# Will this change to a Trainium2 kernel pass its check?

The kernel runs 3 model parts in a row (olmo, olmoed, whisper) on the 8 cores of one Trainium2 chip. It is written with Tile and Bass and kept as a source tree under src/, which a build step joins into one file. The check builds it, runs it in the instruction-level simulator with the race detector on, and compares the outputs with a reference. The source before the change passes.

## The change

~~~diff
--- a/src/olmo/stages.py
+++ b/src/olmo/stages.py
@@ -131,7 +131,7 @@
     down_units(k, 1, (6, 7), copies(k, "ADAD"))
     return k.ex.let_go(*(t[0:1, 0:1] for t in k.part[0]))
 def first_rows(k, next_x):
-    k.fill.emit(4)
+    k.fill.emit(5)
     square_rows(k, fold_partials(k, 0, 1), 0)
     own_sums(k, 0, 0)
     own_rows(k, 0)
--- a/src/olmoed/down.py
+++ b/src/olmoed/down.py
@@ -36,14 +36,14 @@
         copy(out=k.y[:, HALF * n : HALF * (n + 1)], in_=ps_y[n][:])
 def last_expert_by_token(k):
     nc, s = k.nc, slice(CAP * (XC - 1), CAP * XC)
-    rows = k.tile("last_rows", [128, 4, 128], area="tail")
+    rows = k.tile("last_rows", [128, 4, 128], area="tail", at=0)
     blocks = [k.hid_all[:, TEAM - 1, 128 * i + s.start : 128 * (i + 1)] for i in range(4)]
     transposed(k, rows[s], k.turn([128, 4, 128], BF)[s], blocks, nc.vector.tensor_copy)
     yield
     ps = k.turn([128, 4, T])
     for i in range(4):
         nc.tensor.matmul(ps[:, i], lhsT=rows[s, i], rhs=k.put[s, TEAM - 1], start=True, stop=True)
-    out = k.tile("last_by_token", [128, 4, T], area="tail")
+    out = k.tile("last_by_token", [128, 4, T], area="tail", at=1)
     nc.scalar.copy(out=out[:], in_=ps[:])
     yield out
 def expert_rows(k, ps, r, x, i):
--- a/src/olmoed/experts.py
+++ b/src/olmoed/experts.py
@@ -21,7 +21,7 @@
 def token_rms(k):
     nc = k.nc
     k.tile("rstd2", [T, 1], F32, "slots")
-    sum_squares(k, k.rstd2[:], k.x2, k.tile("sq_junk2", [T, D], area="tail")[:])
+    sum_squares(k, k.rstd2[:], k.x2, k.tile("sq_junk2", [T, D], area="tail", at=0)[:])
     inv_rms(k, k.rstd2[:], k.rstd2[:], EPS, 1.0 / D)
     nc.scalar.preload_act_table_set("silu_and_others")
     nc.scalar.copy(out=k.tile("x2_cols", [T, DT], area="cols")[:], in_=k.x2[:, of_member(k, DT, TEAM)])
--- a/src/olmoed/loads.py
+++ b/src/olmoed/loads.py
@@ -30,9 +30,10 @@
         loads += block_loads(k, tiles, src, *GATE_UP_AT[name, c][e], 4)
         k.w |= {(name, e, 2 * c + h): getattr(k, t) for h, t in enumerate(tiles)}
     return loads
-def down_loads(k):
+def down_loads(k, xs):
     loads = []
-    for x, (area, at) in enumerate(DOWN_AT):
+    for x in xs:
+        area, at = DOWN_AT[x]
         src = by_partition(k.ins["w_down"][x])
         n = 4 if x < XT - 1 else 2
         for i in range(0, 4, n):
@@ -52,7 +53,8 @@
 def attention_loads(k):
     return [x for n in ("w_q", "w_k", "w_v") for x in head_loads(k, n)] + out_loads(k)
 def expert_loads(k):
-    return gate_up_loads(k, 0, "w_gate") + gate_up_loads(k, 0, "w_up") + gate_up_loads(k, 1, "w_gate", (0, 1))
+    loads = gate_up_loads(k, 0, "w_gate") + gate_up_loads(k, 0, "w_up") + gate_up_loads(k, 1, "w_gate", (0, 1))
+    return loads[:13], loads[13:]
 def late_expert_loads(k):
     return gate_up_loads(k, 1, "w_gate", (2, 3)) + gate_up_loads(k, 1, "w_up")
 
--- a/src/olmoed/plan.py
+++ b/src/olmoed/plan.py
@@ -13,10 +13,11 @@
     "xT": Span("turn", 0, 4),
     "junk": Span("turn", 12, 4),
     "rows": Span("turn", 20, 4),
-    "hidden": Span("turn", 0, 12, over=("xT",)),
-    "over_a": Span("turn", 12, over=("junk", "rows")),
+    "hidden": Span("turn", 0, 8, over=("xT",)),
+    "over_a": Span("mid", 0, 20, over=("mid", "early")),
     "over_c": Span("turn", 0, 12, over=("xT", "hidden")),
-    "tail": Span("turn", 12, over=("junk", "rows", "over_a")),
+    "tail": Span("turn", 8, 4, over=("over_c", "hidden")),
+    "turn": Span("turn", 12, over=("junk", "rows")),
     "x": Span("rest", 0, 4),
     "slots": Span("rest", 22.5, 3.5),
     "out": Span("rest", 26, 4),
@@ -30,7 +31,7 @@
     ("w_gate", 1): (("mid", 16), ("mid", 24), ("high", 0), ("high", 8)),
     ("w_up", 1): (("high", 16), ("high", 24), ("mid", 0), ("mid", 8)),
 }
-DOWN_AT = [("low", 4 * x) for x in range(16)]
+DOWN_AT = [("turn", 4 * x) for x in range(5)] + [("low", 4 * x) for x in range(11)]
 TURN = (0, 1, 2, 3, 4)
 BANK = {"warm": 5, "sums0": 6, "sums1": 7}
 def receive(k, before):
--- a/src/olmoed/stages.py
+++ b/src/olmoed/stages.py
@@ -3,7 +3,7 @@
 from src.olmoed.attention import (
     attend, norm_factors, raw_scores, rotation_tables, row_sum, send_row_sums, turn_heads, value_rows,
 )
-from src.olmoed.config import DC, F, T
+from src.olmoed.config import DC, F, T, XT
 from src.olmoed.constants import own_tokens, spread_expert_gain, spread_gates, spread_input_gain
 from src.olmoed.experts import exchange_hidden, gate_up_half, gather_tokens, hidden, token_rms
 from src.olmoed.loads import down_loads
@@ -36,13 +36,14 @@
     keep_warm(k, 8, "warm")
     attend(k)
 def partial_rows(k):
-    send_partial_rows(k)
+    return send_partial_rows(k)
+def routing(k):
     spread_gates(k)
     spread_expert_gain(k)
     assign_slots(k)
     slots_on_partitions(k)
     count_tokens(k)
-    keep_warm(k, 12, "warm")
+    keep_warm(k, 6, "warm")
 def finished_rows(k):
     send_residual_rows(k)
 def experts(k):
@@ -52,7 +53,7 @@
     k.ps_g, k.ps_u = k.turn([128, F]), k.turn([128, F])
     k.ps_last = [k.turn([128, F // 2]) for _ in range(2)]
     gate_up_half(k, 0)
-    k.stream(down_loads(k))
+    k.stream(down_loads(k, range(5, XT)))
     slot_scales(k)
     gate_up_half(k, 1, wait=WAIT_UP)
     hidden(k)
--- a/src/schedule.py
+++ b/src/schedule.py
@@ -14,32 +14,38 @@
 from src.whisper import plan as whisper_plan
 from src.whisper import stages as whisper_stages
 from src.whisper.config import T as TEXT
+from src.whisper.masks import masks_on_pool
 def run(olmo, olmoed, whisper):
     olmoed.tile("x", [P, D], area="x")
-    run_olmo(olmo, olmoed)
+    run_olmo(olmo, olmoed, whisper)
     run_olmoed(olmo, olmoed, whisper)
     run_whisper(olmo, olmoed, whisper)
-def run_olmo(olmo, olmoed):
+def run_olmo(olmo, olmoed, whisper):
     with olmo.ex.phase(olmo_plan.PHASE, [*olmo_plan.PHASE.tiles(olmo), olmoed.x]):
         olmo_stages.start(olmo)
         olmo_stages.queries_keys_values(olmo)
         olmo_stages.attention(olmo)
         olmo_stages.output_projection(olmo)
         olmoed_constants(olmoed)
-        olmoed.stream([olmoed_loads.small_load(olmoed), *olmoed_loads.attention_loads(olmoed)])
+        heads = olmoed_loads.attention_loads(olmoed)
+        olmoed.stream([olmoed_loads.small_load(olmoed), *heads[:4]])
         olmo_stages.hidden(olmo)
-        loads = olmoed_loads.expert_loads(olmoed)
-        olmoed.stream(loads[:3])
-        olmo_stages.first_sums(olmo)
+        sent = olmo_stages.first_sums(olmo)
+        olmoed.stream(heads[4:6], behind=sent)
         sent = olmo_stages.first_rows(olmo, olmoed.x)
-        olmoed.stream(loads[3:], behind=sent)
+        early, late = olmoed_loads.expert_loads(olmoed)
+        olmoed.stream(heads[6:] + early, behind=sent)
         olmoed_plan.receive(olmoed, olmo)
         olmoed_stages.prepare(olmoed)
         olmoed_stages.attention(olmoed)
-        olmoed_stages.partial_rows(olmoed)
+        sent = olmoed_stages.partial_rows(olmoed)
+        olmoed.stream(late, behind=sent)
+        olmoed_stages.routing(olmoed)
         olmoed.stream(olmoed_loads.late_expert_loads(olmoed))
         olmoed_stages.finished_rows(olmoed)
         olmo_stages.last_rows(olmo)
+        olmoed.stream(olmoed_loads.down_loads(olmoed, range(5)))
+        masks_on_pool(whisper)
         olmoed_stages.experts(olmoed)
 def run_olmoed(olmo, olmoed, whisper):
     overflow(olmoed)
@@ -55,11 +61,12 @@
         *_, first = add_halves(olmoed, olmoed.halves, whisper.x, range(3), slice(0, TEXT))
         whisper.stream(whisper_loads.input_loads(whisper), behind=first)
         sums_to_rank0(olmoed, olmoed.y, olmoed.halves, TEXT)
-    add_halves(olmoed, olmoed.halves, whisper.x, (3,), slice(0, TEXT))
-    add_halves(olmoed, olmoed.halves, whisper.x, range(4), slice(TEXT, P))
 def run_whisper(olmo, olmoed, whisper):
     with whisper.ex.phase(whisper_plan.PHASE, whisper_stages.receive_buffers(whisper)):
-        whisper_stages.self_attention_half(whisper)
+        hT = whisper_stages.first_norm(whisper)
+        add_halves(olmoed, olmoed.halves, whisper.x, (3,), slice(0, TEXT))
+        add_halves(olmoed, olmoed.halves, whisper.x, range(4), slice(TEXT, P))
+        whisper_stages.self_attention_half(whisper, hT)
         whisper_stages.cross_attention_half(whisper)
         whisper_stages.last_norm(whisper)
         stores = [
--- a/src/whisper/stages.py
+++ b/src/whisper/stages.py
@@ -6,7 +6,7 @@
 from src.whisper.cross_kv import CrossKV
 from src.whisper.layernorm import ln_gathered, ln_input
 from src.whisper.loads import down_loads, query_loads, value_loads
-from src.whisper.masks import build_perm, copy_x_own, fills_on_pool, finish_masks, masks_on_pool
+from src.whisper.masks import build_perm, copy_x_own, fills_on_pool, finish_masks
 from src.whisper.mlp import mlp
 from src.whisper.plan import PHASE, PLAN
 from src.whisper.self_attn import project_qkv, self_attention, self_output
@@ -21,18 +21,19 @@
     return shared
 def prepare(k):
     k.maps("gates")
-    masks_on_pool(k)
     vector_tiles(k)
     k.side = Side(k, "const")
     build_perm(k)
     finish_masks(k)
 def start(k):
     k.fill = Fill()
+    k.gb_a = gain_bias_evac(k, "a", gain_bias_rows(k, "a", "k0"))[0]
     keep_warm(k, PLAN["warm0"], "S1")
-    k.gb_a = gain_bias_evac(k, "a", gain_bias_rows(k, "a", "k0"))[0]
-def self_attention_half(k):
+def first_norm(k):
     hT = ln_input(k)
     copy_x_own(k)
+    return hT
+def self_attention_half(k, hT):
     fills_on_pool(k)
     k.kv = CrossKV(k)
     keep_warm(k, PLAN["warm_a"], "S1")
~~~

## Review

The diff moves areas of olmoed in src/olmoed/plan.py: tail, over_a, hidden and a new turn area, and places five down weights in turn. This read opens that plan from the hunk. Which byte ranges do the areas hold, and which areas is each one declared to lie over?

~~~text
$ cat -n src/olmoed/plan.py | sed -n '1,75p'
1	from src.common.arena import Span
2	from src.common.exchange import Phase
3	from src.common.isa import CORES
4	from src.olmo.plan import flat
5	from src.olmoed.config import DT, F, T, TEAM
6	AREAS = {
7	    "low": Span("low"),
8	    "mid": Span("mid"),
9	    "attn": Span("high"),
10	    "high": Span("high", over=("attn",)),
11	    "const": Span("const", 5.75, 2.25),
12	    "early": Span("mid", 0, 16, over=("mid",)),
13	    "xT": Span("turn", 0, 4),
14	    "junk": Span("turn", 12, 4),
15	    "rows": Span("turn", 20, 4),
16	    "hidden": Span("turn", 0, 12, over=("xT",)),
17	    "over_a": Span("turn", 12, over=("junk", "rows")),
18	    "over_c": Span("turn", 0, 12, over=("xT", "hidden")),
19	    "tail": Span("turn", 12, over=("junk", "rows", "over_a")),
20	    "x": Span("rest", 0, 4),
21	    "slots": Span("rest", 22.5, 3.5),
22	    "out": Span("rest", 26, 4),
23	    "over_b": Span("rest", 26, 12.75, over=("out",)),
24	    "late": Span("rest", 26, 12.75, over=("out", "over_b")),
25	    "cols": Span("rest", 38.75, 1),
26	}
27	GATE_UP_AT = {
28	    ("w_gate", 0): [("low", 8 * e) for e in range(4)],
29	    ("w_up", 0): [("low", 32 + 8 * e) for e in range(4)],
30	    ("w_gate", 1): (("mid", 16), ("mid", 24), ("high", 0), ("high", 8)),
31	    ("w_up", 1): (("high", 16), ("high", 24), ("mid", 0), ("mid", 8)),
32	}
33	DOWN_AT = [("low", 4 * x) for x in range(16)]
34	TURN = (0, 1, 2, 3, 4)
35	BANK = {"warm": 5, "sums0": 6, "sums1": 7}
36	def receive(k, before):
37	    k.st_every = before.ssq_all[0 : 2 * CORES]
38	    k.parts, k.x2, k.x2_tile = flat(before.y_all1), flat(before.y_all0), before.y_all0
39	    k.hid_all = k.parts.rearrange("p (r f) -> p r f", r=TEAM)
40	OVERFLOW = Phase("over_c", {"over_every": ([128, CORES, F],)}, sets=("over",))
41	SUMS = Phase("hidden", {"halves": ([T, CORES, DT],)}, sets=("y", "y_rest"))
~~~

The ranges: turn 0 to 12 now holds xT, hidden at 0 to 8, over_c and the tail at 8 to 12; the new turn area starts at 12, and SUMS puts halves in hidden. This grep follows the area names from src/olmoed/plan.py. Which tiles and Spans in src use them?

~~~text
$ grep -rnE 'area ?= ?"|area=|Span\(|"(over_a|over_b|over_c|tail|hidden|early|late|junk|rows|turn)"' src
src/olmoed/stages.py:18:    k.tile("st", [T, 2], F32, "early")
src/olmoed/down.py:10:    dns = [k.tile(f"dn{n}", [128, DT], area="late") for n in range(2)]
src/olmoed/down.py:34:    k.tile("y", [T, DT], area="late")
src/olmoed/down.py:39:    rows = k.tile("last_rows", [128, 4, 128], area="tail")
src/olmoed/down.py:46:    out = k.tile("last_by_token", [128, 4, T], area="tail")
src/olmoed/experts.py:10:    k.hT = [k.tile(f"hT{n}", [128, 4, XC * CAP], area="late") for n in range(4)]
src/olmoed/experts.py:24:    sum_squares(k, k.rstd2[:], k.x2, k.tile("sq_junk2", [T, D], area="tail")[:])
src/olmoed/experts.py:27:    nc.scalar.copy(out=k.tile("x2_cols", [T, DT], area="cols")[:], in_=k.x2[:, of_member(k, DT, TEAM)])
src/olmoed/experts.py:46:    act, hid = k.tile("act", [128, F], F32, "late"), k.tile("hid", [128, F], area="late")
src/olmoed/experts.py:54:    k.tile("hidT", [128, 4, 128], area="late")
src/olmoed/experts.py:60:    k.ex.to_team(k.hid_all, src, "hidden", TEAM)
src/olmoed/routing.py:6:    mask = k.tile("mask", [T, n], area="early")
src/olmoed/routing.py:13:    take = k.tile("take_all", [T, n, CAP], area="early")
src/olmoed/routing.py:16:    nc.vector.tensor_copy(out=k.tile("take", [T, XC * CAP], area="slots")[:], in_=own)
src/olmoed/routing.py:20:    put, blocks = k.tile("put", [128, TEAM, T], area="slots"), [flat[:, r * 128 : (r + 1) * 128] for r in range(TEAM)]
src/olmoed/routing.py:24:    mask = k.tile("count_mask", [16, 8 * X], area="early")
src/olmoed/routing.py:30:    count = k.tile("count", [1, X], F32, "early")
src/olmoed/overflow.py:12:    k.tile("over", [T, DT], area="slots")
src/olmoed/overflow.py:20:    stage = [k.tile(f"over_w{i}", [128, 8, F], area="over_a") for i in range(2)]
src/olmoed/overflow.py:21:    team = k.tile("over_team", [128, TEAM, 4, T], area="over_a")
src/olmoed/overflow.py:39:    hT = k.tile("over_hT", [128, KT, T], area="over_b")
src/olmoed/overflow.py:45:    rstd = k.tile("over_rstd", [T, 1], F32, "over_b")
src/olmoed/overflow.py:46:    sum_squares(k, rstd[:], k.x2, k.tile("over_junk", [T, D], area="over_b")[:])
src/olmoed/overflow.py:48:    gate = k.tile("over_gate", [T, XC], F32, "over_b")
src/olmoed/overflow.py:62:    act, hid = k.tile("over_act", [T, F], F32, "over_b"), k.tile("over_hid", [T, F], area="over_b")
src/olmoed/overflow.py:67:    hidT = k.tile("over_hidT", [128, 4, T], area="over_b")
src/olmoed/constants.py:8:    diagonal(g, k.tile("half_ident", [128, 128], area="const")[:], 0.5)
src/olmoed/constants.py:9:    triangle(g, k.tile("before", [128, 128], area="const")[:], 1.0, 0.0, lower=False, strict=True)
src/olmoed/constants.py:16:    g.memset(k.tile("rowsel", [128, TR, STEP], area="const")[:], 0.0)
src/olmoed/constants.py:18:    g.memset(k.tile("own", [128, TR, STEP], area="const")[:], 0.0)
src/olmoed/constants.py:32:    every = k.tile("gates_all", [T, X], F32, "early")
src/olmoed/plan.py:7:    "low": Span("low"),
src/olmoed/plan.py:8:    "mid": Span("mid"),
src/olmoed/plan.py:9:    "attn": Span("high"),
src/olmoed/plan.py:10:    "high": Span("high", over=("attn",)),
src/olmoed/plan.py:11:    "const": Span("const", 5.75, 2.25),
src/olmoed/plan.py:12:    "early": Span("mid", 0, 16, over=("mid",)),
src/olmoed/plan.py:13:    "xT": Span("turn", 0, 4),
src/olmoed/plan.py:14:    "junk": Span("turn", 12, 4),
src/olmoed/plan.py:15:    "rows": Span("turn", 20, 4),
(172 lines in all)
~~~

The plan lines show the areas but not the order of use. This read opens src/schedule.py, which the diff reorders. In what order do the phases, loads and additions of the old version stand, and where does whisper's phase open relative to add_halves?

~~~text
$ cat -n src/schedule.py | sed -n '1,80p'
1	from src.common.handover import add_halves, store, store_slots, sums_to_all, sums_to_rank0
2	from src.common.isa import P
3	from src.common.order import follow
4	from src.olmo import plan as olmo_plan
5	from src.olmo import stages as olmo_stages
6	from src.olmo.config import D
7	from src.olmoed import loads as olmoed_loads
8	from src.olmoed import plan as olmoed_plan
9	from src.olmoed import stages as olmoed_stages
10	from src.olmoed.constants import constants as olmoed_constants
11	from src.olmoed.down import down
12	from src.olmoed.overflow import overflow
13	from src.whisper import loads as whisper_loads
14	from src.whisper import plan as whisper_plan
15	from src.whisper import stages as whisper_stages
16	from src.whisper.config import T as TEXT
17	def run(olmo, olmoed, whisper):
18	    olmoed.tile("x", [P, D], area="x")
19	    run_olmo(olmo, olmoed)
20	    run_olmoed(olmo, olmoed, whisper)
21	    run_whisper(olmo, olmoed, whisper)
22	def run_olmo(olmo, olmoed):
23	    with olmo.ex.phase(olmo_plan.PHASE, [*olmo_plan.PHASE.tiles(olmo), olmoed.x]):
24	        olmo_stages.start(olmo)
25	        olmo_stages.queries_keys_values(olmo)
26	        olmo_stages.attention(olmo)
27	        olmo_stages.output_projection(olmo)
28	        olmoed_constants(olmoed)
29	        olmoed.stream([olmoed_loads.small_load(olmoed), *olmoed_loads.attention_loads(olmoed)])
30	        olmo_stages.hidden(olmo)
31	        loads = olmoed_loads.expert_loads(olmoed)
32	        olmoed.stream(loads[:3])
33	        olmo_stages.first_sums(olmo)
34	        sent = olmo_stages.first_rows(olmo, olmoed.x)
35	        olmoed.stream(loads[3:], behind=sent)
36	        olmoed_plan.receive(olmoed, olmo)
37	        olmoed_stages.prepare(olmoed)
38	        olmoed_stages.attention(olmoed)
39	        olmoed_stages.partial_rows(olmoed)
40	        olmoed.stream(olmoed_loads.late_expert_loads(olmoed))
41	        olmoed_stages.finished_rows(olmoed)
42	        olmo_stages.last_rows(olmo)
43	        olmoed_stages.experts(olmoed)
44	def run_olmoed(olmo, olmoed, whisper):
45	    overflow(olmoed)
46	    shared = olmoed_plan.SUMS.tiles(olmoed)
47	    olmoed.nc.gpsimd.memset(olmoed.halves[TEXT:, 1:], 0.0)
48	    with olmoed.ex.phase(olmoed_plan.SUMS, shared):
49	        whisper_stages.prepare(whisper)
50	        whisper.stream(whisper_loads.first_loads(whisper))
51	        down(olmoed)
52	        sums_to_all(olmoed, olmoed.y, olmoed.halves, TEXT)
53	        whisper_stages.start(whisper)
54	        whisper.tile("x", [P, D], area="x")
55	        *_, first = add_halves(olmoed, olmoed.halves, whisper.x, range(3), slice(0, TEXT))
56	        whisper.stream(whisper_loads.input_loads(whisper), behind=first)
57	        sums_to_rank0(olmoed, olmoed.y, olmoed.halves, TEXT)
58	    add_halves(olmoed, olmoed.halves, whisper.x, (3,), slice(0, TEXT))
59	    add_halves(olmoed, olmoed.halves, whisper.x, range(4), slice(TEXT, P))
60	def run_whisper(olmo, olmoed, whisper):
61	    with whisper.ex.phase(whisper_plan.PHASE, whisper_stages.receive_buffers(whisper)):
62	        whisper_stages.self_attention_half(whisper)
63	        whisper_stages.cross_attention_half(whisper)
64	        whisper_stages.last_norm(whisper)
65	        stores = [
66	            store(olmo, olmo.out[0:P, :], olmoed.x[:], whisper.nc.sync),
67	            store_slots(olmo, olmo.out[P:, :], olmo.out_all, whisper.nc.sync),
68	            store(olmoed, olmoed.out[:, :], whisper.x[:], whisper.nc.sync),
69	        ]
70	        follow(whisper.tc, stores[0].ins, whisper.gates["ln_m"], "stores behind an exchange")
71	        whisper_stages.last_product(whisper)
72	    store(whisper, whisper.out[:, :], whisper.recf[:].rearrange("t r c -> t (r c)"), whisper.nc.sync)
~~~

In src/schedule.py lines 58 and 59 read olmoed.halves before whisper's phase at line 61; the diff moves these reads inside that phase. The grep was cut before the whisper Spans. This read opens the whisper plan from line 14 of the schedule. Where do its receive buffers lie relative to turn 0 to 12?

~~~text
$ cat -n src/whisper/plan.py | sed -n '1,70p'
1	from src.common.arena import Span
2	from src.common.exchange import Phase
3	from src.common.isa import F32
4	from src.whisper.config import COLS, GH, HALF, PAD, T
5	AREAS = {
6	    "early": Span("mid", 0, 64),
7	    "later": Span("low"),
8	    "act": Span("turn", 12),
9	    "act_m": Span("turn", 0, 8),
10	    "x": Span("turn", 8, 4),
11	    "const": Span("rest", 4, 4),
12	    "act_c": Span("rest", 8, 14),
13	    "recv": Span("rest", 23.75),
14	}
15	EARLY = ("w_k", "w_v", "w_q", "w_ck", "w_cq", "w_o")
16	BANK = {"k0": 0, "k1": 1, "k2": 2, "t0": 3, "S0": 4, "S0a": 4, "S0b": 5, "S1": 6, "S1a": 6, "S1b": 7}
17	PHASE = Phase(
18	    "recv",
19	    {
20	        **{name: ([128, n * (8 * HALF + PAD)],) for name, n in (("recs_f", 3), ("recmA", 1), ("recmB", 2))},
21	        "rec1": ([T, 8, 86], F32),
22	        "mrec": ([T, GH], F32),
23	        "orec": ([128, GH, HALF],),
24	        "rec2": ([T, 8, 86], F32),
25	        "recd0": ([T, 8, COLS // 2],),
26	        "recd1": ([T, 8, COLS // 2],),
27	        "recf": ([T, 8, COLS],),
28	    },
29	    sets=("mix", "x1", "maxima", "outputs", "mixA", "mixB", "x2", "down0", "down1", "rows"),
30	)
31	PLAN = {
32	    "warm0": 26, "warm_a": 3, "qkvw": 4, "e3w": 14, "e4w": 17, "e5w": 2, "ln_m": 4,
33	    "e1": 14, "e2": 18, "ln_c": 3, "cq": 2, "per_pair": 2,
34	    "rescale_at": 5,
35	    "piece": 1280,
36	    "kv_order": "T00 T01 T10 T11 T20 T21 K00 T30 K01 T31 K02 K03 T40 K04 T41 K05 K06 T50 K07 T51 K08 K09 "
37	                "K10 K11 K12 K13 K14 K15 K16 K17 K18 K19 H0 H2 H4 H6 H8 "
38	                "V00 V01 V10 V11 V20 V21 V30 V31 V40 V41 V50 V51",
39	    "v_evac": "AAADDD",
40	}
~~~

Line 61 of src/schedule.py enters the phase with receive_buffers. This read opens the Phase class imported in src/olmoed/plan.py. What does entering a phase open?

~~~text
$ cat -n src/common/exchange.py | sed -n '1,80p'
1	from contextlib import contextmanager
2	from typing import NamedTuple
3	import concourse.bass as bass
4	from src.common.isa import BF, CHIP, CORES, ENG
5	from src.common.route import ALL_ENGINES, ARMS, PORTS, Core, port_rows
6	GATHER = "R p f -> S p R f"
7	GATHER_ROWS = "R p f -> S (R p) f"
8	class Phase(NamedTuple):
9	    area: str
10	    buffers: dict
11	    sets: tuple
12	    reuse: dict = {}
13	    def tiles(self, k):
14	        return [k.tile(name, shape, *(dtype or (BF,)), area=self.area) for name, (shape, *dtype) in self.buffers.items()]
15	class Exchange:
16	    def __init__(self, tc):
17	        self.tc, self.cc, self.phases = tc, None, 0
18	    @contextmanager
19	    def phase(self, phase, shared):
20	        self.phases += 1
21	        with self.tc.collective(replica_groups=CHIP, shared_outs=[t[:] for t in shared], sems=len(phase.sets)) as self.cc:
22	            self.sems, self.reuse = dict(zip(phase.sets, self.cc.sems)), phase.reuse
23	            self.sent, self.opened, self.arrived, self.counts = {}, {}, {}, {}
24	            yield
25	    def _sem(self, name):
26	        own = self.reuse.get(name, name)
27	        if name not in self.opened:
28	            before = [n for n in self.opened if self.reuse.get(n, n) == own]
29	            between = lambda n: self.opened[n] > self.arrived[before[-1]] and n in self.arrived
30	            assert not before or any(between(n) for n in self.sent if n not in before), f"{name}: semaphore of {before[-1]} in use"
31	            self.opened[name] = len(self.opened) + len(self.arrived)
32	        return self.sems[own]
33	    def _await(self, name, inc, dsts):
34	        sem = self._sem(name)
35	        self.cc.wait_inc(sem, inc, acquire=dsts)
36	        self.arrived[name] = len(self.opened) + len(self.arrived)
37	        self.counts[name] = inc + max((n for other, n in self.counts.items() if self._sem(other) is sem), default=0)
38	    def send(self, dst, src, name, **pattern):
39	        assert name not in self.arrived, f"{name} has arrived"
40	        sem, (incs, dsts) = self._sem(name), self.sent.setdefault(name, ([], []))
41	        incs.append(self.cc.remote_dma_broadcast_einops(dst, src, remote_sem=sem, **pattern))
42	        dsts.append(dst)
43	    def arrive(self, name):
44	        incs, dsts = self.sent[name]
45	        self._await(name, sum(incs), dsts)
46	    def swap(self, dst, src, name, **pattern):
47	        self.send(dst, src, name, **pattern)
48	        self.arrive(name)
49	    def let_go(self, *places):
50	        return [self.tc.nc.gpsimd.tensor_copy(place, place) for place in places][-1]
51	    def gate(self, name):
52	        assert self.phases == 1, "only the first phase starts at 0"
53	        return self._sem(name).sem, self.counts[name]
54	    def _arms(self):
55	        for arm in self.tc.SwitchCoreId(engines=[ENG.Pool], n=ARMS):
56	            yield Core(arm)
57	    def to_rank0(self, slots, name):
58	        sem = self._sem(name)
59	        for core in self._arms():
60	            if core.rank:
61	                to, slot = core.peer(0), slots[:, core.rank, :]
62	                self.cc.remote_dma(slot, slots[:, 0, :], remote_sem=sem, pid=to.pid, routing_id=to.rid, dma_engine_mask=to.mask)
63	            else:
64	                total = sum(core.mask(r, 0).bit_count() for r in range(1, CORES))
65	                self.cc.wait_inc(sem, total, acquire=[slots[:, 1:, :]])
66	    def to_pair(self, moves, name, acquire):
67	        sem, share = self._sem(name), PORTS // len(moves)
68	        for core in self._arms():
69	            assert core.peer(core.rank ^ 1).mask == ALL_ENGINES
70	            dsts = [core.dst(core.rank ^ 1, dst, sem) for dst, _ in moves]
71	            masks = [((1 << share) - 1) << (share * i) for i in range(len(moves))]
72	            self.cc.remote_dma_fused([
73	                bass.RemoteDMATransfer(dma_engine_mask=mask, srcs=[bass.Src(src)], dsts=[dst])
74	                for mask, dst, (_, src) in zip(masks, dsts, moves)
75	            ])
76	        self._await(name, PORTS, acquire)
77	    def to_team(self, every, src, name, team):
78	        sem, busy = self._sem(name), 4
79	        for core in self._arms():
80	            me, pieces = core.rank % team, [[] for _ in range(PORTS)]
~~~

The diff splits self_attention_half after ln_input and copy_x_own, moves the call of masks_on_pool to src/schedule.py, and puts gain_bias_evac before keep_warm in start. This read opens src/whisper/stages.py from that hunk. What does receive_buffers return?

~~~text
$ cat -n src/whisper/stages.py | sed -n '1,70p'
1	from src.common.order import Fill
2	from src.common.place import Side
3	from src.common.products import keep_warm
4	from src.whisper.config import HALF, T
5	from src.whisper.cross_attn import cross_attention, cross_maxima, cross_output, cross_queries
6	from src.whisper.cross_kv import CrossKV
7	from src.whisper.layernorm import ln_gathered, ln_input
8	from src.whisper.loads import down_loads, query_loads, value_loads
9	from src.whisper.masks import build_perm, copy_x_own, fills_on_pool, finish_masks, masks_on_pool
10	from src.whisper.mlp import mlp
11	from src.whisper.plan import PHASE, PLAN
12	from src.whisper.self_attn import project_qkv, self_attention, self_output
13	from src.whisper.vectors import gain_bias_evac, gain_bias_rows, vector_tiles
14	def receive_buffers(k):
15	    shared = PHASE.tiles(k)
16	    for t, n in ((k.recs_f, 3), (k.recmA, 1), (k.recmB, 2)):
17	        k.nc.gpsimd.memset(t[:, 8 * n * HALF:], 0.0)
18	    k.recs = k.recs_f[:, 0:24 * HALF].rearrange("p (r c) -> p r c", r=8)
19	    k.recd = (k.recd0[:], k.recd1[:])
20	    k.nc.gpsimd.memset(k.recf[:, 1:], 0.0)
21	    return shared
22	def prepare(k):
23	    k.maps("gates")
24	    masks_on_pool(k)
25	    vector_tiles(k)
26	    k.side = Side(k, "const")
27	    build_perm(k)
28	    finish_masks(k)
29	def start(k):
30	    k.fill = Fill()
31	    keep_warm(k, PLAN["warm0"], "S1")
32	    k.gb_a = gain_bias_evac(k, "a", gain_bias_rows(k, "a", "k0"))[0]
33	def self_attention_half(k):
34	    hT = ln_input(k)
35	    copy_x_own(k)
36	    fills_on_pool(k)
37	    k.kv = CrossKV(k)
38	    keep_warm(k, PLAN["warm_a"], "S1")
39	    qkv = project_qkv(k, hT)
40	    keep_warm(k, PLAN["qkvw"], "S1", 256)
41	    self_attention(k, *qkv)
42	    k.stream(query_loads(k), behind=k.gates["mix"])
43	    k.fill.emit(PLAN["e1"])
44	    self_output(k)
45	    k.fill.emit(PLAN["e2"])
46	def cross_attention_half(k):
47	    hT = ln_gathered(k, k.rec1, k.gb_c, k.perm[:], "c")
48	    k.stream(value_loads(k), behind=k.gates["ln_c"])
49	    cross_queries(k, hT)
50	    diag = cross_maxima(k)
51	    k.stream(down_loads(k), behind=k.gates["maxima"])
52	    cross_attention(k, diag)
53	    cross_output(k)
54	def last_norm(k):
55	    k.hT_m = ln_gathered(k, k.rec2, k.gb_m, k.c.ident[0:T, 0:T], "m")
56	def last_product(k):
57	    mlp(k, k.hT_m)
~~~

Whisper's receive buffers lie in rest from 23.75, and the reads of halves would be in turn 0 to 8, so those two are apart by region name. The diff runs ln_input from src/whisper/stages.py before the last two add_halves. Which rows and columns of x does ln_input read, and does it write x?

~~~text
$ cat -n src/whisper/layernorm.py | sed -n '1,70p'
1	from src.common.isa import AF, ALU, BF, F32
2	from src.common.norms import inv_rms
3	from src.common.products import keep_warm, transposes
4	from src.whisper.config import COLS, D, EPS, KT, PAD, T
5	from src.whisper.plan import PLAN
6	EVAC = (("D", (0, 1, 2)), ("A", (3, 4)), ("D", (5, 6, 7)), ("A", (8, 9)))
7	READY = (0, 3, 1, 4, 2, 5, 8, 6, 9, 7)
8	def rstd_of(k, mv, tag):
9	    rstd = k.tile("rstd_" + tag, [T, 1], F32, "const")
10	    inv_rms(k, rstd[:], mv[:, 1:2], EPS)
11	    return rstd
12	def transpose_h(k, h, gb, perm, tag):
13	    nc, (gain, bias) = k.nc, gb
14	    flat = k.tile("hT_" + tag, [128, KT * T + PAD], area="act_m" if tag == "m" else "act")
15	    nc.gpsimd.memset(flat[:, KT * T:], 0.0)
16	    hT = flat[:, 0:KT * T].rearrange("p (k t) -> p k t", k=KT)
17	    views = []
18	    for (_, ks), at in zip(EVAC, ("S0a", "S1a", "S0b", "S1b")):
19	        ps = k.bank(at, [128, len(ks), T], BF, f"tr_{tag}{at}")
20	        views.append(ps)
21	        transposes(k, ps, [h[:, i::KT] for i in ks], perm)
22	    if tag == "c":
23	        k.fill.emit(PLAN["ln_c"])
24	    if tag == "m":
25	        keep_warm(k, PLAN["ln_m"], "t0")
26	    for (eng, ks), ps in zip(EVAC, views):
27	        for n, i in enumerate(ks):
28	            if eng == "D":
29	                nc.vector.tensor_scalar(hT[:, i, :], ps[:, n, :], gain[:, i:i + 1], bias[:, i:i + 1], ALU.mult, ALU.add)
30	            else:
31	                nc.scalar.activation(hT[:, i, :], ps[:, n, :], AF.Identity, bias=bias[:, i:i + 1], scale=gain[:, i:i + 1])
32	    return flat, hT
33	def ln_input(k):
34	    v, x = k.nc.vector, k.x[0:T, 0:D]
35	    st, mv = k.tile("st_a", [T, 4, 6], F32, "const"), k.tile("mv_a", [T, 2], F32, "const")
36	    for i in range(4):
37	        v.bn_stats(st[:, i, :], x[:, 320 * i:320 * (i + 1)])
38	    v.bn_aggr(mv[:], st[:])
39	    rstd = rstd_of(k, mv, "a")
40	    h = k.tile("h_a", [T, D], area="act")
41	    v.tensor_scalar(h[:], x, mv[:, 0:1], rstd[:], ALU.subtract, ALU.mult)
42	    return transpose_h(k, h, k.gb_a, k.perm[:], "a")
43	def residual_payload(k, ps, tag):
44	    pay = k.tile("pay_" + tag, [T, 86], F32, "act_m")
45	    pb = pay[:].bitcast(BF)[:, 0:COLS]
46	    k.nc.vector.tensor_copy(pb, ps)
47	    k.nc.vector.bn_stats(pay[:, 80:86], pb)
48	    return pay
49	def split_residual(k, x, tag):
50	    xb, rest = k.tile("xb_" + tag, [T, COLS], area="act_m"), k.tile("xr_" + tag, [T, COLS], F32, "act_m")
51	    k.nc.gpsimd.tensor_copy(xb[:], x[:])
52	    k.nc.gpsimd.tensor_tensor(rest[:], x[:], xb[:], ALU.subtract)
53	    return xb, rest
54	def ln_gathered(k, rec, gb, perm, tag):
55	    v = k.nc.vector
56	    mv = k.tile("mv_" + tag, [T, 2], F32, "const")
57	    k.gates["ln_" + tag] = v.bn_aggr(mv[:], rec[:, :, 80:86])
58	    rstd = rstd_of(k, mv, tag)
59	    x = rec[:].bitcast(BF)[:, :, 0:COLS]
60	    h = k.tile("h_" + tag, [T, D], area="act_m" if tag == "m" else "act")
61	    v.tensor_scalar(h[:].rearrange("t (r c) -> t r c", r=8), x, mv[:, 0:1], rstd[:], ALU.subtract, ALU.mult)
62	    return transpose_h(k, h, gb, perm, tag)
~~~

The exchange lines show that each phase opens a new collective with sems=len(phase.sets). The adds moved in src/schedule.py come from the handover module. Which parts of halves and x does add_halves touch, on which engine, and with what parts for range(3), (3,) and range(4)?

~~~text
$ cat -n src/common/handover.py | sed -n '1,70p'
1	from src.common.isa import ALU, CORES
2	def rows_to_all(k, rows, x):
3	    k.ex.swap(x[:], rows, "x", repeat="R (t b) c -> S (R t) (b c)", sizes={"b": 8})
4	def sums_to_all(k, y, halves, rows):
5	    k.ex.swap(halves[0:rows], y[0:rows], "y", repeat="R p f -> S p R f")
6	def sums_to_rank0(k, y, halves, rows):
7	    k.nc.gpsimd.tensor_copy(halves[rows:, 0], y[rows:])
8	    k.ex.to_rank0(halves[rows:], "y_rest")
9	def add_halves(k, halves, x, ms, rows):
10	    die, w = CORES // 2, halves.shape[2]
11	    add = lambda m: k.nc.vector.tensor_tensor(out=x[rows, w * m : w * (m + 1)], in0=halves[rows, m], in1=halves[rows, die + m], op=ALU.add)
12	    return [add(m) for m in ms]
13	def store_slots(k, out, slots, queue=None):
14	    return store(k, out.rearrange("(r t) (b c) -> (t b) r c", r=CORES, b=8), slots, queue)
15	def store(k, out, rows, queue=None):
16	    return (queue or k.nc.scalar).dma_start(out=out, in_=rows)
~~~

The plan for whisper names x, act, const and recv areas but not their users. The adds and the masks of the diff now run at other times, so this grep lists whisper's tiles, x uses and areas. Who reads or writes x, and which tiles lie in const and in the act areas?

~~~text
$ grep -rnE 'k\.x\b|area=|tile\(|, "(const|act|act_m|act_c|early|later|recv)"' src/whisper
src/whisper/cross_attn.py:27:    mloc = k.tile("mloc", [T, GH], F32, "act")
src/whisper/cross_attn.py:41:    k.tile("mb", [T, GH], area="const")
src/whisper/cross_attn.py:46:    theirs, top, a = k.tile("mb_r", [T, GH], area="const"), k.tile("top", [T, GH], F32, "const"), k.tile("a", [T, GH], F32, "const")
src/whisper/cross_attn.py:54:    A = k.tile("A", [128, GH, T], F32, "act_c")
src/whisper/cross_attn.py:59:    pT = k.tile("pT_c", [128, NKT, GH * T], area="act_c")
src/whisper/cross_attn.py:88:    oth, own = k.tile("oth", [128, GH, HALF], area="act"), k.tile("own", [128, GH, HALF], F32, "act")
src/whisper/cross_attn.py:92:    osum, rl = k.tile("osum", [128, GH, HALF], F32, "act"), k.tile("rl_c", [64, GH, HALF], F32, "act")
src/whisper/cross_attn.py:121:    nc.vector.tensor_tensor(k.tile("x2", [T, COLS], F32, "act_m")[:], yps[0:T, 0:COLS], k.x1r[:], ALU.add)
src/whisper/stages.py:26:    k.side = Side(k, "const")
src/whisper/cross_kv.py:10:        self.memT = k.tile("memT", [128, KT, KEYS], area="later")
src/whisper/cross_kv.py:11:        self.KTp = k.tile("KTp", [128, 3, KEYS], area="later")
src/whisper/masks.py:7:    g.tensor_copy(k.tile("maskq", [HALF, T], area="const")[:, 0:HALF], k.c.causal[0:HALF, 0:HALF])
src/whisper/masks.py:8:    triangle(g, k.tile("maskk", [T, HALF], area="const")[:], 0.0, NEG, lower=False)
src/whisper/masks.py:9:    g.memset(k.tile("low", [T, 1], F32, "const")[:], 0.0)
src/whisper/masks.py:11:    g.tensor_scalar(k.tile("nident", [T, T], area="const")[:], k.c.ident[0:T, 0:T], -1.0, None, ALU.mult)
src/whisper/masks.py:14:    g.memset(k.tile("QBs", [128, 3, 2, HALF], area="act")[:], 0.0)
src/whisper/masks.py:15:    k.tile("mix", [128, HALF, 3], area="act")
src/whisper/masks.py:16:    k.tile("mixA", [128, HALF], area="act")
src/whisper/masks.py:17:    g.memset(k.tile("mixB", [128, HALF, 2], area="act")[64:128, :, 1:2], 0.0)
src/whisper/masks.py:18:    g.memset(k.tile("QBf", [128, 6 * T + PAD], area="act")[:], 0.0)
src/whisper/masks.py:20:    k.tile("Vaug", [128, NKT, GH, 128], area="later")
src/whisper/masks.py:24:    k.side.clear_on_second(k.maskk[:], k.low[:], k.tile("keep", [T, 1], F32, "const")[:])
src/whisper/masks.py:26:    swap, ident = k.tile("swap", [T, T], area="const"), k.c.ident
src/whisper/masks.py:29:    k.side.choose(k.tile("perm", [T, T], area="const")[:], ident[0:T, 0:T], swap[:])
src/whisper/masks.py:31:    k.nc.scalar.copy(k.tile("x_own", [T, COLS], area="act")[:], k.x[0:T, own(k, COLS)])
src/whisper/mlp.py:21:    hid = k.tile("hid", [128, 5 * T + PAD], area="act_c")
src/whisper/mlp.py:34:        part = k.tile(f"part{h}", [T, 8, COLS // 2], area="act_c")
src/whisper/vectors.py:7:    k.gb_rows = {t: k.tile("gb_" + t, [2 * len(t), D], area="early") for t in ("a", "cm")}
src/whisper/vectors.py:8:    k.row = {n: k.tile("row_" + n, [1, w], area="early") for n, w in ROWS.items()}
src/whisper/vectors.py:9:    k.nc.vector.memset(k.tile("vbias", [20, 128], area="early")[:], 0.0)
src/whisper/vectors.py:32:    gb = k.tile("gbf_" + t, [128, 2 * len(t), KT], F32, "const")
src/whisper/vectors.py:38:    k.nc.vector.tensor_copy(k.tile("vb", [128, 8], F32, "const")[:], ps[:, 0:8])
src/whisper/vectors.py:39:    k.nc.vector.tensor_copy(k.tile("bcv", [128, 12], area="const")[:], ps[:, 8:20])
src/whisper/self_attn.py:18:    kT = k.tile("kT", [128, 3, T], area="act")
src/whisper/self_attn.py:19:    v = k.tile("v", [T, GH + 1, 64], area="act")
src/whisper/self_attn.py:32:    d = k.tile(name, [n, GH, n], area="act")
src/whisper/self_attn.py:46:    nm = k.tile("nm_s", [HALF, GH], F32, "const")
src/whisper/self_attn.py:57:    pT = k.tile("pT_s", [T, GH, HALF], area="act")
src/whisper/self_attn.py:64:    rl = k.tile("rl_s", [128, 3, HALF], F32, "act")
src/whisper/self_attn.py:82:    x1 = k.tile("x1", [T, COLS], F32, "act_m")
(54 lines in all)
~~~

ln_input reads x[0:T, 0:D] and writes no x; add_halves writes w columns per part on the vector engine. The plan's import names src/common/arena.py. Placement there decides every byte the diff reuses. How are over and at handled?

~~~text
$ cat -n src/common/arena.py | sed -n '1,80p'
1	from itertools import combinations, cycle
2	from typing import NamedTuple
3	from concourse import mybir
4	from src.common.isa import BF, F32, PSUM
5	KIB = 1024
6	ZONES = {"low": (0, 64), "mid": (64, 32), "high": (96, 32), "turn": (128, 32), "const": (160, 8), "rest": (168, 39.75)}
7	BANK_BYTES = 2048
8	class Span(NamedTuple):
9	    zone: str
10	    lo: float = 0
11	    size: float | None = None
12	    over: tuple = ()
13	    def range(self):
14	        start, whole = ZONES[self.zone]
15	        first = int((start + self.lo) * KIB)
16	        return first, first + int((whole - self.lo if self.size is None else self.size) * KIB)
17	def check_areas(layer, spans):
18	    for m, n in combinations(spans, 2):
19	        (a, b), (c, d) = spans[m].range(), spans[n].range()
20	        assert b <= c or d <= a or m in spans[n].over or n in spans[m].over, f"{layer}: areas {m} and {n} share bytes"
21	class Area:
22	    def __init__(self, pool, name, span):
23	        self.pool, self.name, self.places = pool, name, {}
24	        self.lo, self.hi = span.range()
25	        self.next = self.lo
26	    def tile(self, name, shape, dtype=BF, at=None):
27	        size = mybir.dt.size(dtype)
28	        for n in shape[1:]:
29	            size *= n
30	        size = -(-size // 32) * 32
31	        if at is not None:
32	            offset = self.lo + int(at * KIB)
33	        else:
34	            offset, room = self.places.setdefault(name, (self.next, size))
35	            assert size <= room, f"{name}: the first tile of this name was smaller"
36	            self.next = max(self.next, offset + room)
37	        assert self.lo <= offset and offset + size <= self.hi, f"{name}: area {self.name} is {offset + size - self.hi} bytes too small"
38	        return self.pool.tile(shape, dtype, name=name, tag=f"{name}_{offset}", offset=offset)
39	class Arena:
40	    def __init__(self, tc, stack):
41	        self.sbuf = stack.enter_context(tc.tile_pool(name="arena", bufs=1))
42	        self.psum = stack.enter_context(tc.tile_pool(name="banks", bufs=1, space=PSUM))
43	    def areas(self, layer, spans):
44	        check_areas(layer, spans)
45	        return {name: Area(self.sbuf, f"{layer}.{name}", span) for name, span in spans.items()}
46	    def bank(self, i, shape, dtype=F32, name="ps"):
47	        return self.psum.tile(shape, dtype, name=f"{name}_b{i}", tag=f"{name}_b{i}", offset=BANK_BYTES * i)
48	class Banks:
49	    def __init__(self, arena, names, turn):
50	        self.arena, self.names, self.turn = arena, names, cycle(turn)
51	    def tile(self, at, shape, dtype=F32, name="ps"):
52	        return self.arena.bank(self.names.get(at, at), shape, dtype, name)
53	    def next(self, shape, dtype=F32):
54	        return self.arena.bank(next(self.turn), shape, dtype)
~~~

Arena lines 26 to 38 place each tile of an area at a fixed byte in one shared pool, and bank tiles go to a second pool (lines 42 and 47); what the pools wait for was not shown. check_areas at 17 to 20 demands a declared over. The diff calls masks_on_pool, so const at rest 4 to 8, inside olmo's phase. Which olmo tiles lie in rest, and do any overlap 4 to 8?

~~~text
$ cat -n src/olmo/plan.py | sed -n '1,60p'
1	from src.common.arena import Span
2	from src.common.exchange import Phase
3	from src.common.isa import BF, CORES, F32, P
4	from src.olmo.config import CW, H, YW
5	AREAS = {
6	    "gate_up": Span("low"),
7	    "down": Span("mid"),
8	    "x": Span("high", 0, 8),
9	    "xT": Span("high", 8, 8),
10	    "rope": Span("high", 16, 14),
11	    "rows": Span("high", 30, 2),
12	    "over": Span("turn"),
13	    "const": Span("const", 4.5, 1.25),
14	    "recv": Span("rest", 4, 18.5),
15	    "small": Span("rest", 30),
16	}
17	PHASE = Phase(
18	    "recv",
19	    {
20	        "mix_all1": ([P, CORES, H, P],),
21	        "y_all1": ([P, CORES, YW], F32),
22	        "y_own0": ([P, YW], F32),
23	        "y_own1": ([P, YW], F32),
24	        "ssq_all": ([4 * CORES, P], F32),
25	        "y_all0": ([P, CORES, YW], F32),
26	        "mix_all0": ([P, CORES, H, P],),
27	    },
28	    sets=("ssq", "mix0", "mix1", "y1", "part1"),
29	    reuse={
30	        "y0": "ssq", "parts": "ssq", "part0": "mix0", "x2": "mix0", "x": "mix1", "hidden": "mix1", "sums": "y1", "rows1": "y1",
31	    },
32	)
33	def flat(t):
34	    t = t[:].rearrange("p r c -> p (r c)").bitcast(BF) if len(t.shape) == 3 else t[:].rearrange("p r h t -> p (r h t)")
35	    return t[:, 0 : CORES * CW]
36	def receive_again(k):
37	    k.part_all = [flat(k.mix_all0), flat(k.mix_all1)]
38	    k.out_all = k.part_all[0].rearrange("p (r c) -> p r c", r=CORES)
39	DEPTH = 4
~~~

Whisper's grep showed self_attn.py line 82 placing x1 in act_m, which is turn 0 to 8, the bytes of halves that the moved adds read. This read follows that line. Which engines write and read act_m tiles there, and does anything in self-attention precede or order them against the adds?

~~~text
$ cat -n src/whisper/self_attn.py | sed -n '36,95p'
36	    return (h // 2, h % 2) if h < 4 else (2, 1)
37	def self_attention(k, kT, v):
38	    nc, QB, ident, ones = k.nc, k.QBs, k.c.ident, k.c.ones
39	    s_ps, t_ps = k.bank("S1a", name="sa_ps"), k.bank("S1b", name="st_s_ps")
40	    s5 = s_ps[0:HALF, 0:GH * T].rearrange("q (h k) -> q h k", h=GH)
41	    nc.tensor.matmul(s5[:], ident[0:HALF, 0:HALF], bcast_lead(k.maskq[:], GH), start=True, stop=False)
42	    for h in range(GH):
43	        p, s = head_at(h)
44	        nc.tensor.matmul(s5[:, h, :], QB[:, p, s, :], kT[:, p, :], start=False, stop=(h == GH - 1))
45	    gb = gain_bias_rows(k, "cm", "k1")
46	    nm = k.tile("nm_s", [HALF, GH], F32, "const")
47	    row_max(k, nm[:], s5[:])
48	    diag = diagonals(k, ident[0:HALF, 0:HALF], nm, "diag_s")
49	    k.gb_c, k.gb_m = gain_bias_evac(k, "cm", gb)
50	    tq = GH * HALF
51	    t5 = t_ps[0:T, 0:tq]
52	    nc.tensor.matmul(t5.rearrange("k (h q) -> k h q", h=GH), ident[0:T, 0:T], bcast_lead(k.maskk[:], GH), start=True, stop=False)
53	    for p in range(3):
54	        q = QB[:, p, p // 2:, :].rearrange("d s t -> d (s t)")
55	        nc.tensor.matmul(t5[:, 2 * HALF * p:min(2 * HALF * (p + 1), tq)], kT[:, p, :], q, start=False, stop=False)
56	    nc.tensor.matmul(t5, ones[0:HALF, 0:T], diag[:].rearrange("q h t -> q (h t)"), start=False, stop=True)
57	    pT = k.tile("pT_s", [T, GH, HALF], area="act")
58	    exponents(k, pT[:], t5.rearrange("k (h q) -> k h q", h=GH))
59	    O, L = k.bank("S0a", [128, 3, HALF], name="o_s_ps"), k.bank("S0b", [128, 3, HALF], name="l_s_ps")
60	    def per_head(dst, src):
61	        for h in range(GH):
62	            lo, n = 64 * (h % 2), (1 if h < 4 else 2)
63	            nc.tensor.matmul(dst[lo:lo + 64 * n, h // 2, :], src(h, n), pT[:, h, :], start=True, stop=True)
64	    rl = k.tile("rl_s", [128, 3, HALF], F32, "act")
65	    per_head(L, lambda h, n: ones[0:T, 0:64 * n])
66	    inverse = inverse_ln(k, rl[:], L[:])
67	    next(inverse)
68	    per_head(O, lambda h, n: v[:, h:h + n, :].rearrange("t h d -> t (h d)"))
69	    next(inverse)
70	    k.gates["mix"] = nc.vector.tensor_tensor(k.mix[:].rearrange("p t b -> p b t"), O[:], rl[:], ALU.mult)
71	    k.ex.swap(k.recs, k.mix[:].rearrange("p t b -> p (t b)"), "mix", repeat=GATHER)
72	def self_output(k):
73	    nc = k.nc
74	    yps = k.bank("t0", name="y1_ps")
75	    y, at = yps[:, 0:COLS], [(g, b) for g in range(4) for b in range(3)]
76	    open_with_bias(k, y, "b_o")
77	    nc.tensor.matmul(y, k.c.ident[0:T, :], k.x_own[:], start=False, stop=False)
78	    mixT = lambda i: k.recs_f[:, 288 * at[i][0] + at[i][1]:288 * at[i][0] + at[i][1] + 3 * 127 + 1:3]
79	    contract(k, y, mixT, lambda i: k.w_o[:, *at[i], :], range(len(at)), first=False)
80	    pay = residual_payload(k, yps[0:T, 0:COLS], "1")
81	    k.ex.swap(k.rec1[:], pay[:], "x1", repeat=GATHER)
82	    x1 = k.tile("x1", [T, COLS], F32, "act_m")
83	    nc.scalar.copy(x1[:], yps[0:T, 0:COLS])
84	    k.x1b, k.x1r = split_residual(k, x1, "1")
~~~

Olmo's recv spans rest 4 to 22.5, so masks_on_pool in const at rest 4 to 8 meets its first receive buffer, mix_all1, while that phase is open. Self-attention reaches act_m after the moved adds. Open: the pool's release rule, the treatment of shared buffers, and the last reader of mix_all1. Does the changed kernel pass?

## Verdict

1. The change moves olmoed areas, loads five down weights early into turn, builds whisper's masks in olmo's phase and runs the last adds inside whisper's phase.
2. Arena spans: hidden is turn 0 to 8, tail 8 to 12, the new turn area 12 to 32, and over_a mid 0 to 20. Each overlap in AREAS is declared, as check_areas (arena.py 17-20) demands. Overflow staging therefore leaves the bytes of the early down weights.
3. Late reads of halves: SUMS places them in turn 0 to 8, where whisper's act_m lies. Whisper's receive buffers start at rest 23.75, so peers write elsewhere. The adds are vector instructions (handover.py 9-12) and precede self_output. pay_1 is written by vector (layernorm.py 44-47) and x1 by scalar (self_attn.py 82-83); both need the pool's tile dependency, likely present but not read.
4. ln_input reads x[0:T, 0:D], with four chunks of 320 columns. Three adds come before it; the width DT was not read, but these columns are likely complete.
5. Open and heaviest: masks in rest 4 to 8 overlap olmo's recv at rest 4 to 22.5, where mix_all1 is first. They come after olmo last_rows, so its last use is likely past, but neither that nor the collective's exit was read.
6. Queue order of the moved loads is also open; no cycle was seen. The weighed outcome is a pass.

Forecast: passes.

## The check

~~~text
tile_stack_olmo_olmoed_whisper.py: 49 modules, 2280 lines
Relative error of output 0 in the simulator: 4.606e-03
Relative error of output 1 in the simulator: 5.827e-03
Relative error of output 2 in the simulator: 6.940e-03
1 passed
~~~

## What the pass rests on

The check passed with all three outputs close to the reference. The early down weights in turn from 12 stay live across overflow, so the move of over_a to mid is a candidate guard. This grep looks at the library behind arena.py line 38. Which lines decide what happens when a tile takes bytes of a tile still to be read?

~~~text
$ grep -rnE 'overlap|offset.*release|released|conflicting' lib/concourse/tile.py
(library or docs, not printed)
~~~

This read opens src/olmoed/overflow.py, which the first area grep showed placing over_w and over_team in over_a. Are the stage tiles written on every run or under a condition, and by which instruction?

~~~text
$ cat -n src/olmoed/overflow.py | sed -n '1,80p'
1	from src.common.exchange import GATHER
2	from src.common.isa import AF, ALU, BF, F32, bcast_mid
3	from src.common.norms import inv_rms, sum_squares
4	from src.common.place import of_team
5	from src.common.products import contract, transposed
6	from src.common.stream import by_partition
7	from src.olmoed.config import CAP, D, DT, EPS, F, KT, T, TEAM, XC, XT
8	from src.olmoed.experts import gathered
9	from src.olmoed.plan import OVERFLOW
10	def overflow(k):
11	    nc = k.nc
12	    k.tile("over", [T, DT], area="slots")
13	    nc.gpsimd.memset(k.over[:], 0.0)
14	    most = nc.values_load(k.top_count[0:1, 0:1], min_val=0, max_val=T)
15	    with k.tc.If(most > CAP):
16	        overflow_body(k)
17	    nc.scalar.preload_act_table_set("natural_log_exp_and_others")
18	def overflow_body(k):
19	    token_inputs(k)
20	    stage = [k.tile(f"over_w{i}", [128, 8, F], area="over_a") for i in range(2)]
21	    team = k.tile("over_team", [128, TEAM, 4, T], area="over_a")
22	    shared = OVERFLOW.tiles(k)
23	    ps = k.bank("sums0", [T, DT], name="ps_y")
24	    for e in range(XC):
25	        hidT = hidden_rows(k, e, stage)
26	        with k.ex.phase(OVERFLOW, shared):
27	            k.ex.swap(k.over_every[:], hidT[:].rearrange("p k t -> p (k t)"), "over", repeat=GATHER)
28	        k.nc.scalar.copy(
29	            out=team[:].rearrange("p r k t -> p r (k t)"), in_=k.over_every[:, of_team(k, TEAM, TEAM)]
30	        )
31	        for r in range(TEAM):
32	            w = stage[r % 2][:, 0:4]
33	            k.stream.now(w, by_partition(k.ins["w_down"][XC * r + e]), k.nc.scalar)
34	            edges = (e == 0 and r == 0, e == XC - 1 and r == TEAM - 1)
35	            contract(k, ps[:], lambda i: team[:, r, i], lambda i: w[:, i], range(4), *edges)
36	    k.nc.vector.tensor_copy(out=k.over[:], in_=ps[:])
37	def token_inputs(k):
38	    nc = k.nc
39	    hT = k.tile("over_hT", [128, KT, T], area="over_b")
40	    for n in range(4):
41	        ps, ks = k.turn([128, 4, T]), slice(4 * n, 4 * n + 4)
42	        for i in range(4):
43	            gathered(k, n, i, k.c.ident[:], ps[:, i])
44	        nc.vector.tensor_tensor(out=hT[:, ks], in0=ps[:], in1=bcast_mid(k.gm[:, ks], T), op=ALU.mult)
45	    rstd = k.tile("over_rstd", [T, 1], F32, "over_b")
46	    sum_squares(k, rstd[:], k.x2, k.tile("over_junk", [T, D], area="over_b")[:])
47	    inv_rms(k, rstd[:], rstd[:], EPS, 1.0 / D)
48	    gate = k.tile("over_gate", [T, XC], F32, "over_b")
49	    nc.vector.scalar_tensor_tensor(
50	        out=gate[:], in0=k.slot[:, XT:], scalar=float(CAP), in1=k.gates[:, XT:], op0=ALU.is_ge, op1=ALU.mult
51	    )
52	    nc.vector.tensor_scalar(out=gate[:], in0=gate[:], scalar1=rstd[:], scalar2=None, op0=ALU.mult)
53	def hidden_rows(k, e, stage):
54	    nc, pair = k.nc, []
55	    for n in ("w_gate", "w_up"):
56	        ps = k.turn([T, F])
57	        for c, w in enumerate(stage):
58	            src = k.ins[n][e].rearrange("(c i p j) f -> c p i (j f)", c=2, i=2, j=4)[c]
59	            k.stream.now(w[:].rearrange("p (i j) f -> p i (j f)", i=2), src, nc.scalar)
60	            contract(k, ps[:], lambda j: k.over_hT[:, 8 * c + j], lambda j: w[:, j], range(8), c == 0, c == 1)
61	        pair.append(ps)
62	    act, hid = k.tile("over_act", [T, F], F32, "over_b"), k.tile("over_hid", [T, F], area="over_b")
63	    nc.scalar.activation(out=act[:], in_=pair[0][:], func=AF.Silu, scale=k.over_rstd[:])
64	    nc.vector.scalar_tensor_tensor(
65	        out=hid[:], in0=pair[1][:], scalar=k.over_gate[:, e : e + 1], in1=act[:], op0=ALU.mult, op1=ALU.mult
66	    )
67	    hidT = k.tile("over_hidT", [128, 4, T], area="over_b")
68	    transposed(k, hidT[:], k.turn([128, 4, T], BF), [hid[:, i::4] for i in range(4)], nc.vector.tensor_copy)
69	    return hidT
~~~

No output about the readers of the early down weights is in hand yet. This read opens src/olmoed/down.py from the diff's hunk. Where are the down weights of experts 0 to 4 read, and is that after overflow in the order of src/schedule.py?

~~~text
$ cat -n src/olmoed/down.py | sed -n '1,60p'
1	from src.common.isa import BF
2	from src.common.products import copies, transposed
3	from src.olmoed.config import CAP, DT, T, TEAM, XC, XT
4	HALF = DT // 2
5	def down(k):
6	    nc = k.nc
7	    ps_y = [k.bank(f"sums{n}", [T, HALF], name="ps_y") for n in range(2)]
8	    add_to(k, ps_y, k.half_ident[:], k.x2_cols, start=True)
9	    add_to(k, ps_y, k.c.ident[:], k.over)
10	    dns = [k.tile(f"dn{n}", [128, DT], area="late") for n in range(2)]
11	    steps = last_expert_by_token(k)
12	    next(steps)
13	    for r in range(TEAM - 1):
14	        ps = k.turn([128, DT])
15	        for i in range(4):
16	            for x in range(XC):
17	                expert_rows(k, ps[:], r, x, i)
18	        if r == 0:
19	            by_token = next(steps)
20	        (nc.scalar.copy if r % 2 else nc.vector.tensor_copy)(out=dns[r % 2][:], in_=ps[:])
21	        if r:
22	            add_tokens(k, ps_y, r - 1, dns[(r - 1) % 2])
23	    r = TEAM - 1
24	    ps = k.turn([128, DT])
25	    for i in range(4):
26	        for x in range(XC - 1):
27	            expert_rows(k, ps[:], r, x, i)
28	    add_tokens(k, ps_y, r - 1, dns[(r - 1) % 2])
29	    rows, dn = slice(0, CAP * (XC - 1)), dns[r % 2]
30	    nc.vector.tensor_copy(out=dn[rows], in_=ps[rows])
31	    for i in range(4):
32	        add_to(k, ps_y, by_token[:, i], k.wd[XT - 1, i])
33	    add_to(k, ps_y, k.put[rows, r], dn[rows], stop=True)
34	    k.tile("y", [T, DT], area="late")
35	    for n, copy in enumerate(copies(k, "DA")):
36	        copy(out=k.y[:, HALF * n : HALF * (n + 1)], in_=ps_y[n][:])
37	def last_expert_by_token(k):
38	    nc, s = k.nc, slice(CAP * (XC - 1), CAP * XC)
39	    rows = k.tile("last_rows", [128, 4, 128], area="tail", at=0)
40	    blocks = [k.hid_all[:, TEAM - 1, 128 * i + s.start : 128 * (i + 1)] for i in range(4)]
41	    transposed(k, rows[s], k.turn([128, 4, 128], BF)[s], blocks, nc.vector.tensor_copy)
42	    yield
43	    ps = k.turn([128, 4, T])
44	    for i in range(4):
45	        nc.tensor.matmul(ps[:, i], lhsT=rows[s, i], rhs=k.put[s, TEAM - 1], start=True, stop=True)
46	    out = k.tile("last_by_token", [128, 4, T], area="tail", at=1)
47	    nc.scalar.copy(out=out[:], in_=ps[:])
48	    yield out
49	def expert_rows(k, ps, r, x, i):
50	    s = slice(CAP * x, CAP * (x + 1))
51	    hid = k.hid_all[:, r, 128 * i + CAP * x : 128 * i + CAP * (x + 1)]
52	    k.nc.tensor.matmul(ps[s, :], lhsT=hid, rhs=k.wd[XC * r + x, i], start=(i == 0), stop=(i == 3))
53	def add_tokens(k, ps_y, r, dn):
54	    add_to(k, ps_y, k.put[:, r], dn, stop=(r == TEAM - 1))
55	def add_to(k, ps_y, lhsT, rhs, start=False, stop=False):
56	    for n in range(2):
57	        k.nc.tensor.matmul(ps_y[n][:], lhsT=lhsT, rhs=rhs[:, HALF * n : HALF * (n + 1)], start=start, stop=stop)
~~~

overflow.py lines 20 and 21 place staging inside an If body, and down.py line 52 reads the weights later. The grep in lib/concourse/tile.py pointed to lines such as 2724, which do not decide the rule for shared bytes. Do the pages in docs say whether a new tile waits for later readers of an old one?

~~~text
$ grep -rnE 'slot.*(wait|release|deadlock)|(release|deadlock).*(tile|slot)|overlap.*tile|still.*read' docs
(library or docs, not printed)
~~~

The docs grep pointed to docs/trainium-docs/programming-models/02-tile.md line 48, on tiles placed by offset, and line 246, on releases that depend on every accessor; line 48 was cut. This read opens it. Does the first write of the new tile wait for later readers of an older tile, and what is reported when that is circular?

~~~text
$ cat -n docs/trainium-docs/programming-models/02-tile.md | sed -n '46,54p'
(library or docs, not printed)
~~~

Lines 46 to 50 of the Tile page say that the first write of a tile placed by offset waits for the last use of the tiles written earlier on the same bytes. The same page's line 246 says that releases depend on all accessors. With staging back at turn 12 over the early down weights, is the circular wait found at the build?

The over_a area at mid 0 to 20 keeps overflow's staging tiles off turn 12 to 32, where down_loads(range(5)) has already placed down weights. Those weights are read in down(), which follows overflow() in src/schedule.py. With over_a back at turn 12, the first write of over_w0, over_w1 or over_team must wait for the last use of those weights. That use stands behind the If body that holds the staging writes. The scheduler should find the cycle.

~~~diff
--- a/src/olmoed/plan.py
+++ b/src/olmoed/plan.py
@@ -14,7 +14,7 @@
     "junk": Span("turn", 12, 4),
     "rows": Span("turn", 20, 4),
     "hidden": Span("turn", 0, 8, over=("xT",)),
-    "over_a": Span("mid", 0, 20, over=("mid", "early")),
+    "over_a": Span("turn", 12, over=("junk", "rows", "turn")),
     "over_c": Span("turn", 0, 12, over=("xT", "hidden")),
     "tail": Span("turn", 8, 4, over=("over_c", "hidden")),
     "turn": Span("turn", 12, over=("junk", "rows")),
~~~

Likely a deadlock at the build: Tile's scheduler should refuse the kernel with a message on a tile slot or release, naming likely over_w0 and a down weight tile in turn. The 8 cores should never run and no race should be reported.

~~~text
tile_stack_olmo_olmoed_whisper.py: 49 modules, 2280 lines
E   concourse.bass_interp.DeadlockException: Deadlock detected!
E   Tile over_w0_2671 (needed by I-2637, BassTileConditionalBlock from src/olmoed/overflow.py:15) is waiting for a slot of tag 'over_w0_143360' of pool 'arena' (bufs=1); live tiles on the bytes of that tag's free slots: wd0_0_2115, wd1_0_2116.
E   If tiles on the same bytes must be live at the same time, give one of them other bytes, for example with offset= or a larger ring window.
Core 0 deadlocked waiting for tile slot over_w0_2671 (space=SB, bytes=1048576, tag=Some("over_w0_143360_arena_95")) in I-2637
(cores stuck: [0]; every core's waits and its program are in check.log)
1 failed
~~~

## Why

The change loads down weights 0 to 4 into turn from 12 before overflow() in src/schedule.py, and down() reads them after it. In src/olmoed/plan.py it also moves over_a, which holds over_w0, over_w1 and over_team, to mid 0 to 20, and this version passed. With over_a put back at turn 12, Tile's scheduler refused the build: over_w0, needed by the If block at overflow.py:15, waited for a slot while wd0_0 and wd1_0 were live on those bytes. The runs do not isolate the masks laid over olmo's receive area, the later reads of halves, or the queue order of the loads. In these runs the build went through where overflow's staging and the down weights loaded before it held separate bytes, and was refused where they shared them.

Read before the verdict: src/olmoed/plan.py:1-75, src/schedule.py:1-80, src/whisper/plan.py:1-70, src/common/exchange.py:1-80, src/whisper/stages.py:1-70, src/whisper/layernorm.py:1-70, src/common/handover.py:1-70, src/common/arena.py:1-80, src/olmo/plan.py:1-60, src/whisper/self_attn.py:36-95.
